# Will this change to a Trainium2 kernel pass its check?

The kernel runs 3 model parts in a row (starcoder3, gmlpb, pe) on the 8 cores of one Trainium2 chip. It is written with Tile and Bass and kept as a source tree under src/, which a build step joins into one file. The check builds it, runs it in the instruction-level simulator with the race detector on, and compares the outputs with a reference. The source before the change passes.

## The change

~~~diff
--- a/src/gmlpb/layer.py
+++ b/src/gmlpb/layer.py
@@ -2,8 +2,9 @@
 from src.common.order import section
 from src.common.root import Output
 from src.common.setup import turn_vectors
-from src.gmlpb import features, loads, rows
+from src.gmlpb import features, loads, positions, rows
 from src.gmlpb.config import ROWS, TILES
+from src.pe import enter
 from src.pe import layer as pe_layer
 from src.pe.config import SCALE
 def vectors(k):
@@ -29,6 +30,8 @@
     meet.gather(all_.rearrange("p c t s -> p c (t s)"), stats, "R p f -> S p R f")
     late()
     features.values(k, b)
+    if b:
+        enter.tables(k)
     k.rest.fill("gm_stats")
     features.normalize(k, b)
     features.mix(k, b)
@@ -42,6 +45,7 @@
     outs = buffers(k, 0) + buffers(k, 1) + k.rest.buffers(range(3)) + [low.all[:]]
     with meeting(k, outs) as meet:
         block(k, 0, lambda: m["sc_y0"][0:ROWS, :], meet, lambda: low.send(meet))
+        positions.constants(k, 1)
         pe_layer.early_loads(k)
         rows.collect(k, 0, "gm_x")
         block(k, 1, lambda: m["gm_x"][:], meet, lambda: k.rest.send(meet, range(3)))
--- a/src/pe/attend.py
+++ b/src/pe/attend.py
@@ -4,9 +4,9 @@
 from src.common.weave import run as run_woven
 from src.common.weave import weave
 from src.pe.config import COLS, DIM, HEADS, P, TILES, TOKENS
-OUT = (4, 5)
+OUT = 4
 def query_tile(k, t, head):
-    m, dims, bank = k.mem, slice(DIM * head, DIM * head + DIM), OUT[t % 2]
+    m, dims, bank = k.mem, slice(DIM * head, DIM * head + DIM), OUT
     return Tile(
         query=lambda: m["pe_q"][dims, P * t : P * t + P],
         keys=lambda: m["pe_k"][dims, :],
@@ -20,7 +20,7 @@
 def run(k, extra):
     m = k.mem
     weights, turned = Ring([f"pe_p{i}" for i in range(3)]), Ring([f"pe_pT{i}" for i in range(3)])
-    att, banks = Attention(k, Ring([0, 1]), weights, turned, Ring([2, 3]), m["small"]), Ring([6, 7])
+    att, banks = Attention(k, Ring([0, 1]), weights, turned, Ring([2, 3]), m["small"]), Ring([5, 6, 7])
     parts = Parts(k, banks)
     def project(t, j, mixed):
         cols = slice(512 * j, 512 * j + 512)
@@ -31,7 +31,7 @@
         others = [lambda mixed, work=extra.pop(0): work(banks)] if extra else []
         return others + ([lambda mixed: project(t, one, mixed)] if 0 <= t < TILES else [])
     def mixed_out(t):
-        return m["pe_mix"][:, P * t : P * t + P], k.bank(OUT[t % 2])[:, 0:P]
+        return m["pe_mix"][:, P * t : P * t + P], k.bank(OUT)[:, 0:P]
     def everything():
         steps = [query_tile(k, t, head) for t in range(TILES) for head in range(HEADS)]
         mixed = yield from weave(k, att, steps, HEADS, mixed_out, pieces)
--- a/src/pe/layer.py
+++ b/src/pe/layer.py
@@ -24,7 +24,6 @@
         enter.norm(k)
         meet.gather_turned(m["pe_h"][:], m["pe_h_own"])
         y1.send(meet)
-    enter.tables(k)
     for one in (*before, y1):
         one.write()
     k.rest.fill("pe_h")
@@ -36,8 +35,8 @@
     with meeting(k, recv + [m["pe_h2"][:], high[0].all[:], *k.rest.buffers(range(3, 5))]) as meet:
         k.rest.send(meet, range(3, 5))
         attend.run(k, k.rest.pieces(3))
+        send_parts(k, meet)
         high[0].send(meet)
-        send_parts(k, meet)
         owned.base(k, 0, lambda cols: m["gm_y"][0:48, :])
         k.rest.fill("pe_parts")
         with section(k, "pe_mid"):
--- a/src/schedule.py
+++ b/src/schedule.py
@@ -15,8 +15,8 @@
     k.stream, k.side_stream = Stream(k, "sp", k.sp, 12), Stream(k, "act", k.act, 5)
     with k.tc.manual_schedule():
         program(k)
-GAPS = {"upA": 2, "low": 3, "gm_norm": 1, "gm_h": 3, "gm_stats": 2, "gm_parts": 2}
-GAPS |= {"pe_h": 4, "pe_qkv": 2, "pe_parts": 2, "pe_h2": 3}
+GAPS = {"upA": 1, "low": 3, "gm_norm": 1, "gm_h": 3, "gm_stats": 2, "gm_parts": 2}
+GAPS |= {"pe_h": 5, "pe_qkv": 2, "pe_parts": 2, "pe_h2": 3}
 def program(k):
     k.rest = Rest(k, GAPS)
     setup.matrices(k)
--- a/src/starcoder3/attend.py
+++ b/src/starcoder3/attend.py
@@ -4,10 +4,10 @@
 from src.common.weave import run as run_woven
 from src.common.weave import weave
 from src.starcoder3.config import COLS, HEADS, P, TILES, WINDOW_TILES
-OUT = (4, 5)
+OUT = 4
 def query_tile(k, t, head):
     m, first = k.mem, max(0, t - WINDOW_TILES + 1)
-    n, bank = t - first + 1, OUT[t % 2]
+    n, bank = t - first + 1, OUT
     return Tile(
         query=lambda: m["sc_q"][:, head, P * t : P * t + P],
         keys=lambda: m["sc_kT"][:, P * first : P * t + P],
@@ -27,7 +27,7 @@
         self.k, self.extra = k, []
         weights, turned = Ring([f"sc_p{i}" for i in range(3)]), Ring([f"sc_pT{i}" for i in range(3)])
         self.att = Attention(k, Ring([0, 1]), weights, turned, Ring([2, 3]), k.mem["small"])
-        self.banks = Ring([6, 7])
+        self.banks = Ring([5, 6, 7])
         self.parts = Parts(k, self.banks)
         steps = [query_tile(k, t, head) for t in range(TILES) for head in range(HEADS)]
         self.it = weave(k, self.att, steps, HEADS, self.mixed_out, self.pieces)
@@ -39,7 +39,7 @@
         work = [lambda mixed, j=j: project(self.k, self.parts, t, j, mixed[t]) for j in (first, first + 1)]
         return work + [self.extra.pop(0) for _ in range(min(2, len(self.extra)))]
     def mixed_out(self, t):
-        psum = self.k.bank(OUT[t % 2])[:, 0 : P * HEADS].rearrange("q (h t) -> q h t", h=HEADS)
+        psum = self.k.bank(OUT)[:, 0 : P * HEADS].rearrange("q (h t) -> q h t", h=HEADS)
         return self.k.mem["sc_mix"][:, :, P * t : P * t + P], psum
     def run(self, name, iterations):
         run_woven(self.k, name, self.att, self.banks, iterations, self.it)
--- a/src/starcoder3/layer.py
+++ b/src/starcoder3/layer.py
@@ -69,9 +69,9 @@
         gm_layer.vectors(k)
         up.blocks(k, A, 0)
         sum_b(k)
-        up.blocks(k, A, 1, range(2))
+        up.blocks(k, A, 1, range(3))
         residual.turn_and_send(k, B, meet, [0, 1, 6, 7])
-        up.blocks(k, A, 1, range(2, UP_BLOCKS))
+        up.blocks(k, A, 1, range(3, UP_BLOCKS))
         residual.add_bias(k, B, "b_down")
     k.stream.hold(["sc_recv4"])
     k.stream.send([loads.w_down(k, b) for b in range(3, UP_BLOCKS)])
@@ -99,8 +99,7 @@
         for b in range(2):
             gm_positions.transpose(k, b)
         k.rest.fill("upA")
-        for b in range(2):
-            gm_positions.constants(k, b)
+        gm_positions.constants(k, 0)
         for half in range(2):
             up.blocks(k, B, half)
         low_columns(k, B.tiles, meet)
~~~

## Review

The change moves constants, tables and sends, narrows the attention output to bank 4 and alters GAPS. Which files make up src, and how are they named?

~~~text
$ wc -l src/*
    1 src/NAME
  206 src/build.py
   27 src/common/arena.py
   54 src/common/attention.py
   10 src/common/collect.py
   28 src/common/consts.py
   40 src/common/exchange.py
   24 src/common/flip.py
   40 src/common/kern.py
   26 src/common/norm_rows.py
   47 src/common/order.py
   24 src/common/parts.py
   23 src/common/root.py
   25 src/common/rope.py
   12 src/common/rows.py
   45 src/common/setup.py
   11 src/common/softmax.py
   22 src/common/stream.py
   29 src/common/vectors.py
   33 src/common/weave.py
    6 src/gmlpb/config.py
   73 src/gmlpb/features.py
   48 src/gmlpb/layer.py
   38 src/gmlpb/loads.py
   43 src/gmlpb/plan.py
   39 src/gmlpb/positions.py
   28 src/gmlpb/rows.py
    7 src/main.py
   43 src/pe/attend.py
    8 src/pe/config.py
   34 src/pe/enter.py
   68 src/pe/layer.py
   18 src/pe/loads.py
   24 src/pe/mlp.py
   38 src/pe/owned.py
   42 src/pe/plan.py
   38 src/pe/qkv.py
   28 src/schedule.py
   19 src/shards.py
    3 src/stages.py
   49 src/starcoder3/attend.py
   22 src/starcoder3/config.py
   32 src/starcoder3/down.py
   32 src/starcoder3/kv.py
  109 src/starcoder3/layer.py
   42 src/starcoder3/ln1.py
   38 src/starcoder3/loads.py
   75 src/starcoder3/plan.py
   40 src/starcoder3/q.py
   43 src/starcoder3/residual.py
   52 src/starcoder3/rest.py
   21 src/starcoder3/up.py
 1927 total
~~~

The listing shows src/starcoder3/rest.py with 52 lines, likely the class Rest that takes GAPS in src/schedule.py. How does a gap count decide what fill emits and what remains for later?

~~~text
$ cat -n src/starcoder3/rest.py | sed -n '1,52p'
1	from src.common.order import Ring, section
2	from src.common.parts import Parts
3	from src.common.root import Output
4	from src.starcoder3 import down
5	from src.starcoder3.config import A, B, COLS, TILES
6	PIECES = COLS - 1
7	class Rest:
8	    def __init__(self, k, gaps):
9	        self.k, self.gaps, self.made, self.sent, self.summed, self.turn = k, gaps, 0, 0, 0, 0
10	    def fill(self, gap):
11	        n = self.gaps[gap]
12	        if not n:
13	            return
14	        k, groups = self.k, range(self.made, min(self.made + n, PIECES * TILES))
15	        if not groups:
16	            return self.sums(n)
17	        self.turn += 1
18	        with section(k, f"sc_rest{self.turn}"):
19	            parts = Parts(k, Ring([6, 7]), ("act",))
20	            for g in groups:
21	                down.group(k, parts, g // PIECES, 1 + g % PIECES)
22	            parts.banks.over(k)
23	        self.made = groups.stop
24	    def buffers(self, tiles):
25	        return [self.k.mem[f"sc_high_recv{t}"][:] for t in tiles]
26	    def send(self, meet, tiles):
27	        assert tiles.stop * PIECES <= self.made
28	        down.send(self.k, meet, "high", tiles)
29	        self.sent = tiles.stop
30	    def sums(self, n):
31	        k, last = self.k, PIECES if self.sent < TILES else 2 * PIECES
32	        steps = range(self.summed, min(self.summed + n, last))
33	        if not steps or self.sent < A.n:
34	            return
35	        with section(k, f"sc_sums{self.summed}"):
36	            banks = Ring([6, 7])
37	            for i in steps:
38	                down.high_rows(k, (A, B)[i // PIECES], 1 + i % PIECES, banks)
39	            banks.over(k)
40	        self.summed = steps.stop
41	    def pieces(self, n):
42	        steps = range(self.summed, self.summed + n)
43	        self.summed = steps.stop
44	        return [lambda banks, i=i: down.high_rows(self.k, (A, B)[i // PIECES], 1 + i % PIECES, banks) for i in steps]
45	    def output(self, tiles):
46	        k = self.k
47	        chunk = A if tiles.start < B.first else B
48	        def rows(t):
49	            first = 16 * (t - chunk.first)
50	            return k.mem[f"sc_x1{chunk.name}"][first : first + 16, :]
51	        out = k.outs[0][128 * tiles.start : 128 * tiles.stop, 512:]
52	        return Output(k, f"y0_high{tiles.start}", rows, 512 * COLS, out, tiles, 512)
~~~

The listing shows src/gmlpb/layer.py with 48 lines, where enter.tables and positions.constants now stand in the meeting. What else stands in block and in the layer around these two calls?

~~~text
$ cat -n src/gmlpb/layer.py | sed -n '1,48p'
1	from src.common.exchange import meeting
2	from src.common.order import section
3	from src.common.root import Output
4	from src.common.setup import turn_vectors
5	from src.gmlpb import features, loads, rows
6	from src.gmlpb.config import ROWS, TILES
7	from src.pe import layer as pe_layer
8	from src.pe.config import SCALE
9	def vectors(k):
10	    with section(k, "gm_vectors"):
11	        turn_vectors(k, 1, 5, scaled=[("pe_b_q", SCALE)])
12	def weights(k):
13	    for b in range(2):
14	        k.stream.send(loads.w_in(k, b) + loads.w_out(k, b) + [loads.positions(k, b)])
15	    k.stream.send(loads.late_biases(k))
16	def buffers(k, b):
17	    m = k.mem
18	    return [m[f"gm_h{b}"][:], m[f"gm_allstats{b}"][:]] + [m[f"gm_recv{b}{t}"][:] for t in range(TILES)]
19	def block(k, b, x, meet, late):
20	    m = k.mem
21	    rows.stats(k, b, x)
22	    k.rest.fill("gm_norm")
23	    rows.turn(k, b, x)
24	    meet.gather(m[f"gm_h{b}"][:], m["gm_h_own"][:], "R q b t -> S q b R t")
25	    rows.add_bias(k, b, x)
26	    k.rest.fill("gm_h")
27	    features.gates(k, b)
28	    stats, all_ = m["gm_stats"][:].rearrange("p t s -> p (t s)"), m[f"gm_allstats{b}"][:]
29	    meet.gather(all_.rearrange("p c t s -> p c (t s)"), stats, "R p f -> S p R f")
30	    late()
31	    features.values(k, b)
32	    k.rest.fill("gm_stats")
33	    features.normalize(k, b)
34	    features.mix(k, b)
35	    features.output(k, b)
36	    for t in range(TILES):
37	        meet.scatter_rows(m[f"gm_recv{b}{t}"][:], m[f"gm_part{t}"][:])
38	    k.rest.fill("gm_parts")
39	def run(k):
40	    m = k.mem
41	    low = Output(k, "y0_low", lambda t: m["sc_y0"][16 * t : 16 * t + 16, :], 512, k.outs[0][:, 0:512], range(5))
42	    outs = buffers(k, 0) + buffers(k, 1) + k.rest.buffers(range(3)) + [low.all[:]]
43	    with meeting(k, outs) as meet:
44	        block(k, 0, lambda: m["sc_y0"][0:ROWS, :], meet, lambda: low.send(meet))
45	        pe_layer.early_loads(k)
46	        rows.collect(k, 0, "gm_x")
47	        block(k, 1, lambda: m["gm_x"][:], meet, lambda: k.rest.send(meet, range(3)))
48	    return low
~~~

The printed lines show that Rest.fill at src/starcoder3/rest.py 10-23 takes gap counts cumulatively, and line 27 depends on made, lines 32 and 42 on summed. The listing shows src/starcoder3/layer.py with 109 lines, where the change moves up.blocks and positions.constants. What stands there from line 80 on, and where do low, upA and the constants stand?

~~~text
$ cat -n src/starcoder3/layer.py | sed -n '80,109p'
80	        gm_positions.permute(k, b)
81	def sum_b(k):
82	    with section(k, "sc_sumB"):
83	        sums = Ring([6, 7])
84	        for j in range(COLS):
85	            residual.collect_piece(k, B, j, sums)
86	        sums.over(k)
87	    residual.norm(k, B)
88	def low_columns(k, tiles, meet):
89	    with section(k, f"sc_low{tiles[0]}"):
90	        parts = Parts(k, Ring([4, 5, 6]))
91	        for t in tiles:
92	            down.group(k, parts, t, 0)
93	        parts.banks.over(k)
94	    down.send(k, meet, "low", tiles)
95	def mlp(k):
96	    m = k.mem
97	    with meeting(k, [m[f"sc_low_recv{t}"][:] for t in range(TILES)]) as meet:
98	        low_columns(k, A.tiles, meet)
99	        for b in range(2):
100	            gm_positions.transpose(k, b)
101	        k.rest.fill("upA")
102	        for b in range(2):
103	            gm_positions.constants(k, b)
104	        for half in range(2):
105	            up.blocks(k, B, half)
106	        low_columns(k, B.tiles, meet)
107	        k.rest.fill("low")
108	    with section(k, "sc_low"):
109	        k.over(down.low_rows(k, 7), 7, "sc_y0")
~~~

The listing shows src/starcoder3/plan.py with 75 lines, likely the memory placement of the first layer. At which offsets and for how long do the starcoder3 tiles live?

~~~text
$ cat -n src/starcoder3/plan.py | sed -n '1,75p'
1	from src.common.kern import BF16, F32
2	from src.starcoder3.config import A, B, CHUNKS, COLS, GROUPS, HALF, HEADS, KT, ROWS, TILES, TOKENS, UP_BLOCKS, WIDTH
3	SLOT = 6144
4	RA, RB, RC, RD, RE, RF, S = 0, 31232, 61952, 92672, 129536, 147968, 166400
5	def place(k, s):
6	    at = k.mem.place
7	    weights(at)
8	    first_norm(at)
9	    for i, c in enumerate(CHUNKS):
10	        at(f"sc_x1{c.name}", [c.rows, WIDTH], BF16, s + 6144 * i, ("start", "end"))
11	    s += 12288
12	    at("sc_bias_kv", [1, 512], BF16, s, ("start", "sc_kv"))
13	    places = {"bias0": s, "att": s + 4096, "mix": s + 16640, "h2own": s + 20480, "end": s + 24320}
14	    attention(at, places)
15	    for h in range(2):
16	        at(f"sc_h2A_own{h}", [128, HALF, A.rows], BF16, places["bias0"] + 2048 + 768 * h, ("sc_collectA", "sc_upA"))
17	        own = places["end"] + 3200 if h else places["h2own"] + 2560
18	        at(f"sc_h2B_own{h}", [128, HALF, B.rows], BF16, own, ("sc_collectA", "sc_upA"))
19	        at(f"sc_h2A{h}", [128, 8, HALF, A.rows], BF16, RA + 6400 * h, ("sc_collectA", "sc_upA"))
20	        at(f"sc_h2B{h}", [128, 8, HALF, B.rows], BF16, RA + 12800 + 9216 * h, ("sc_collectA", "sc_upB"))
21	    at("sc_hidA", [128, UP_BLOCKS, 256], BF16, places["att"], ("sc_upA", "gm_1"))
22	    at("sc_hidB", [128, UP_BLOCKS, 384], BF16, places["att"] + 3072, ("sc_upA", "pe_in"))
23	    at("sc_n2A", [A.rows, WIDTH], BF16, RB, ("sc_collectA", "sc_collectA"))
24	    at("sc_n2B", [48, WIDTH], BF16, RB + SLOT, ("sc_collectA", "sc_upA"))
25	    for t in range(TILES):
26	        at(f"sc_part{t}", [128, WIDTH], BF16, RB + SLOT * t, ("sc_att", "sc_att" if t < 2 else "sc_collectA"))
27	        at(f"sc_recv{t}", [128, WIDTH], BF16, RC + SLOT * t, ("sc_att", "sc_collectA"))
28	        at(f"sc_low_part{t}", [128, 512], BF16, RB + SLOT * t, ("sc_upB", "gm_0"))
29	        at(f"sc_low_recv{t}", [128, 512], BF16, RC + SLOT * t, ("sc_upA", "gm_0"))
30	        at(f"sc_high_part{t}", [128, 512 * (COLS - 1)], BF16, RB + SLOT * t + 1024, ("gm_0", "pe_in"))
31	        at(f"sc_high_recv{t}", [128, 512 * (COLS - 1)], BF16, RD + 5120 * t, ("gm_0", "end"))
32	    at("sc_affine", [128, 4, KT], F32, places["end"] + 2560, ("start", "sc_upA"))
33	    at("vec_rows1", [128, 128], BF16, places["end"] + 2944, ("start", "sc_upA"))
34	    at("sc_affine_raw", [128, 4, KT], BF16, RC + 4 * SLOT + 1280, ("start", "sc_ln1"))
35	    at("sc_y0", [ROWS, 512], BF16, places["end"], ("gm_0", "end"))
36	    return places
37	def weights(at):
38	    for g in range(4):
39	        at(f"sc_wk{g}", [128, 6, 256], BF16, RB + SLOT * g, ("start", "sc_kv"))
40	        at(f"sc_wv{g}", [128, 6, 256], BF16, RB + SLOT * g + 3072, ("start", "sc_kv"))
41	        at(f"sc_wq{g}", [128, 6, 384], BF16, RE + 4608 * g, ("start", "sc_q"))
42	        at(f"sc_wup{g}", [128, 6, 768], BF16, RD + 9216 * g, ("start", "sc_upB"))
43	    for h in range(HEADS):
44	        at(f"sc_wo{h}", [128, WIDTH], BF16, RF + SLOT * h, ("start", "sc_collectA"))
45	    for b in range(UP_BLOCKS):
46	        base, first = (RE, "sc_att") if b < 3 else (RF, "sc_upA")
47	        at(f"sc_wdown{b}", [128, WIDTH], BF16, base + SLOT * (b % 3), (first, "gm_1"))
48	def first_norm(at):
49	    at("sc_x", [ROWS, WIDTH], BF16, RC, ("start", "sc_ln1"))
50	    at("sc_n", [ROWS, WIDTH], BF16, RC + SLOT, ("start", "sc_ln1"))
51	    own, all_ = RC + 2 * SLOT, RA
52	    for g, n in enumerate(GROUPS):
53	        at(f"sc_h_own{g}", [128, n, ROWS], BF16, own, ("start", "sc_kv"))
54	        at(f"sc_h{g}", [128, 8, n, ROWS], BF16, all_ + 256 * (g == 3), ("start", "sc_q"))
55	        own, all_ = own + 160 * n, all_ + 1280 * n
56	    at("sc_k_rows", [ROWS, 256], BF16, RC + 2 * SLOT + 3840, ("start", "sc_kv"))
57	    at("sc_k_dup", [128, 8, ROWS], BF16, RC + 2 * SLOT + 4352, ("start", "sc_kv"))
58	    at("sc_v_dup", [ROWS, 8, 128], BF16, RC + 3 * SLOT, ("start", "sc_kv"))
59	    at("sc_rot_raw", [128, 2, TILES, 64], BF16, RC + 3 * SLOT + 2048, ("start", "sc_ln1"))
60	    at("vec_rows0", [128, 128], BF16, RC + 3 * SLOT + 4608, ("start", "sc_q"))
61	    at("sc_k_raw", [128, 8, ROWS], BF16, RC + 4 * SLOT, ("start", "sc_q"))
62	def attention(at, places):
63	    s = places["att"]
64	    at("sc_q", [128, HEADS, TOKENS], BF16, s, ("sc_q", "sc_att"))
65	    at("sc_kT", [128, TOKENS], BF16, s + 3840, ("sc_q", "sc_att"))
66	    at("sc_v", [128, TILES, 128], BF16, s + 5120, ("sc_kv", "sc_att"))
67	    for i in range(3):
68	        at(f"sc_p{i}", [128, 512], BF16, s + 6400 + 1024 * i, ("sc_att", "sc_att"))
69	        at(f"sc_pT{i}", [128, 512], BF16, s + 9472 + 1024 * i, ("sc_att", "sc_att"))
70	        at(f"sc_raw{i}", [128, 384], BF16, s + 6400 + 768 * i, ("sc_q", "sc_q"))
71	    for i in range(4):
72	        at(f"sc_turn{i}", [128, 384], BF16, s + 8704 + 768 * i, ("sc_q", "sc_q"))
73	    at("sc_mix", [128, HEADS, TOKENS], BF16, places["mix"], ("sc_att", "sc_collectA"))
74	    at("sc_cos", [128, TOKENS], BF16, places["h2own"], ("start", "sc_q"))
75	    at("sc_sin", [128, TOKENS], BF16, places["h2own"] + 1280, ("start", "sc_q"))
~~~

The listing shows src/gmlpb/plan.py with 43 lines, likely the placement of gm tiles. Which tiles stand there, and where do those of the moved positions.constants lie?

~~~text
$ cat -n src/gmlpb/plan.py | sed -n '1,43p'
1	from src.common.kern import BF16, F32
2	from src.gmlpb.config import KT, OWN, ROWS, TILES
3	from src.starcoder3.plan import RA, RB, RC, RD, SLOT
4	def place(k, places):
5	    at, end = k.mem.place, places["end"]
6	    for b in range(2):
7	        last = f"gm_{b}"
8	        slot, wide, small = RC + SLOT * b + 1024, RC + SLOT * (2 + b) + 1024, RC + SLOT * 4 + 1024
9	        at(f"gm_wg{b}", [128, KT, OWN], BF16, slot, ("sc_upA", last))
10	        at(f"gm_wv{b}", [128, KT, OWN], BF16, slot + 1536, ("sc_upA", last))
11	        at(f"gm_wout{b}0", [128, 512], BF16, slot + 3072, ("sc_upA", last))
12	        at(f"gm_wout{b}1", [64, 512], BF16, slot + 4096, ("sc_upA", last))
13	        at(f"gm_wposT{b}", [128, TILES, 512], BF16, wide, ("sc_upA", last))
14	        at(f"gm_c{b}1", [64, 512], BF16, wide + 4096, ("sc_upA", last))
15	        at(f"gm_c{b}0", [128, 512], BF16, small + 1024 * b, ("sc_upA", last))
16	        at(f"gm_rowsum{b}", [1, 512], BF16, small + 2048 + 1024 * b, ("sc_upA", "gm_1"))
17	        at(f"gm_wpos{b}", [128, TILES, 512], BF16, RB + SLOT * (3 + b) + 1024, ("sc_upA", "sc_upB"))
18	    for b in range(2):
19	        at(f"gm_bg{b}", [1, OWN], BF16, end + 1024 + 384 * b, ("start", "gm_1"))
20	        at(f"gm_bs{b}", [1, OWN], BF16, end + 1792 + 384 * b, ("start", "gm_1"))
21	        at(f"gm_bo{b}", [ROWS, 512], BF16, places["bias0"] + 1024 * b, ("sc_upA", "gm_1"))
22	        at(f"gm_wperm{b}", [128, TILES, 512], BF16, RB + SLOT * (0 if b == 0 else 2) + 1024, ("sc_upA", "sc_upB"))
23	        at(f"gm_bp{b}", [1, 512], BF16, RB + SLOT * (3 + b) + 5120, ("sc_upA", "sc_upB"))
24	    low, high = RA, RA + 12800
25	    at("gm_h0", [128, KT, 8, ROWS], BF16, low, ("gm_0", "gm_1"))
26	    at("gm_h1", [128, KT, 8, ROWS], BF16, RD + 25600, ("gm_0", "gm_1"))
27	    at("gm_v", [128, TILES, OWN], BF16, low + 4096, ("gm_0", "gm_1"))
28	    at("gm_n", [128, TILES, OWN], BF16, low + 5632, ("gm_0", "gm_1"))
29	    at("gm_u0", [128, 512], BF16, low + 7168, ("gm_0", "gm_1"))
30	    at("gm_u1", [64, 512], BF16, low + 8192, ("gm_0", "gm_1"))
31	    at("gm_z0", [128, 512], BF16, low + 9216, ("gm_0", "gm_1"))
32	    at("gm_z1", [64, 512], BF16, low + 10240, ("gm_0", "gm_1"))
33	    at("gm_stats", [128, TILES, 6], F32, low + 11264, ("gm_0", "gm_1"))
34	    at("gm_allstats0", [128, 8, TILES, 6], F32, low + 11360, ("gm_0", "gm_1"))
35	    at("gm_allstats1", [128, 8, TILES, 6], F32, RD + 33792, ("gm_0", "gm_1"))
36	    at("gm_x", [ROWS, 512], F32, high, ("gm_0", "gm_1"))
37	    at("gm_rows_n", [ROWS, 512], BF16, high + 2048, ("gm_0", "gm_1"))
38	    at("gm_h_own", [128, KT, ROWS], BF16, high + 3072, ("gm_0", "gm_1"))
39	    for t in range(TILES):
40	        at(f"gm_part{t}", [128, 512], BF16, high + 3584 + 1024 * t, ("gm_0", "gm_1"))
41	        at(f"gm_recv0{t}", [128, 512], BF16, high + 7680 + 1024 * t, ("gm_0", "gm_1"))
42	        at(f"gm_recv1{t}", [128, 512], BF16, RD + 29696 + 1024 * t, ("gm_0", "gm_1"))
43	    at("gm_y", [ROWS, 512], BF16, high + 16384, ("gm_1", "end"))
~~~

The listing shows src/gmlpb/positions.py with 39 lines, which holds permute, transpose and constants. Which tiles, engines and PSUM banks does constants use for block 1?

~~~text
$ cat -n src/gmlpb/positions.py | sed -n '1,39p'
1	from src.common.flip import flip
2	from src.common.order import Ring, section
3	from src.gmlpb.config import BLOCKS, P, TILES
4	def permute(k, b):
5	    m = k.mem
6	    with section(k, f"gm_permute{b}"):
7	        for q in range(TILES):
8	            out = m[f"gm_wperm{b}"][:, q, :].rearrange("q (c t p) -> q c t p", t=TILES, p=16)
9	            raw = m[f"gm_wpos{b}"][:, q, :].rearrange("q (t c p) -> q c t p", t=TILES, p=16)
10	            k.POOL.mark(k.pool.tensor_copy(out, raw))
11	def transpose(k, b):
12	    m = k.mem
13	    with section(k, f"gm_transpose{b}"):
14	        banks, lines = Ring([4, 5]), ((k.ACT, k.act.copy), (k.DVE, k.dve.tensor_copy))
15	        for q in range(TILES):
16	            bank = banks.take(k.PE)
17	            blocks = [m[f"gm_wperm{b}"][:, q, P * t : P * t + P] for t in range(TILES)]
18	            view, turned = flip(k, bank, blocks, m["ident"][:], P)
19	            line, copy = lines[q % 2]
20	            line.wait(turned)
21	            banks.free(line.mark(copy(m[f"gm_wposT{b}"][:, :, P * q : P * q + P], view)))
22	        banks.over(k)
23	def constants(k, b):
24	    m = k.mem
25	    with section(k, f"gm_constants{b}"):
26	        sums = k.bank(4)[0:1, :]
27	        for t in range(TILES):
28	            last = k.pe.matmul(sums, m["ones"][:, 0:1], m[f"gm_wposT{b}"][:, t, :], start=t == 0, stop=t == TILES - 1)
29	        k.ACT.wait(k.PE.mark(last))
30	        row = m[f"gm_rowsum{b}"]
31	        ready = k.ACT.mark(k.act.copy(row[:], sums))
32	        k.over(ready, 4)
33	        k.PE.wait(ready)
34	        for i, (first, size) in enumerate(BLOCKS):
35	            psum = k.bank(5 + i)[0:size, :]
36	            k.pe.matmul(psum, m[f"gm_bs{b}"][:, first : first + size], row[:], start=True, stop=False)
37	            last = k.PE.mark(k.pe.matmul(psum, m["ones"][0:1, 0:size], m[f"gm_bp{b}"][:], start=False, stop=True))
38	            k.ACT.wait(last)
39	            k.over(k.ACT.mark(k.act.copy(m[f"gm_c{b}{i}"][:], psum)), 5 + i, f"gm_c{b}{i}")
~~~

The lines show constants at src/gmlpb/positions.py 37 reading gm_bp1, placed at src/gmlpb/plan.py 23 until sc_upB, in the slot of sc_high_part4 (src/starcoder3/plan.py 30); this is an overlap hazard. The listing shows src/common/order.py with 47 lines, which likely defines section and Ring. How are bank handovers between sections and rings ordered?

~~~text
$ cat -n src/common/order.py | sed -n '1,47p'
1	from contextlib import contextmanager
2	class Line:
3	    def __init__(self, k, engine, name):
4	        self.k, self.engine, self.count = k, engine, 0
5	        self.sem = k.tc.alloc_semaphore(name)
6	    def mark(self, instruction):
7	        instruction.then_inc(self.sem, 1)
8	        self.count += 1
9	        return self, self.count, self.k.section_id
10	    def wait(self, *points):
11	        for point in points:
12	            if isinstance(point, list):
13	                self.wait(*point)
14	            elif point and point[2] == self.k.section_id:
15	                self.engine.wait_ge(point[0].sem, point[1])
16	    def wait_own(self):
17	        self.engine.wait_ge(self.sem, self.count)
18	class Ring:
19	    def __init__(self, buffers):
20	        self.buffers, self.credit, self.turn, self.at = list(buffers), [None] * len(buffers), 0, 0
21	    def take(self, writer):
22	        self.at = self.turn % len(self.buffers)
23	        self.turn += 1
24	        writer.wait(self.credit[self.at])
25	        return self.buffers[self.at]
26	    def free(self, points, at=None):
27	        self.credit[self.at if at is None else at] = points
28	    def over(self, k):
29	        for name, points in zip(self.buffers, self.credit):
30	            if points:
31	                k.over(points, name)
32	@contextmanager
33	def section(k, name):
34	    k.section_id += 1
35	    for line in k.lines:
36	        line.count = 0
37	    k.touched, k.listed, done = {}, {}, {}
38	    with k.tc.tile_critical(name=name, done=done):
39	        yield
40	        for name, tensor in k.touched.items():
41	            points = k.listed.get(name) or [(line, line.count) for line in k.lines if line.count]
42	            for point in points:
43	                done.setdefault((point[0].sem, point[1]), []).append(tensor[:])
44	        for line in k.lines:
45	            if line.count:
46	                done.setdefault((line.sem, line.count), [])
47	    k.touched = k.listed = None
~~~

The listing shows src/common/attention.py with 54 lines, where Tile and Attention are likely defined. How are the output banks acquired, written and released across heads and tiles?

~~~text
$ cat -n src/common/attention.py | sed -n '1,54p'
1	from src.common.flip import flip
2	from src.common.softmax import exponent, scale_rows
3	class Tile:
4	    def __init__(self, query, keys, masks, value, n, out, bank, last):
5	        self.query, self.keys, self.masks, self.value, self.n = query, keys, masks, value, n
6	        self.out, self.bank, self.last = out, bank, last
7	class Attention:
8	    def __init__(self, k, scores, weights, turned, banks, small):
9	        self.k, self.scores, self.weights, self.turned, self.banks, self.small = k, scores, weights, turned, banks, small
10	        self.count, self.out_credit = 0, {}
11	    def begin(self, tile):
12	        k, width, keys = self.k, 128 * tile.n, tile.keys()
13	        scores = k.bank(self.scores.take(k.PE))[:, 0:width]
14	        view = scores if len(keys.shape) == 2 else scores.rearrange("q (t c p) -> q t c p", c=8, p=16)
15	        last = k.pe.matmul(view, tile.query(), keys, start=True, stop=not tile.masks)
16	        for i, (at, mask) in enumerate(tile.masks):
17	            cols = scores[:, 128 * at : 128 * at + 128]
18	            last = k.pe.matmul(cols, k.mem["ident"][:], k.mem[mask][:], start=False, stop=i == len(tile.masks) - 1)
19	        tile.slot, at = self.count % len(self.weights.buffers), 2 * (self.count % 8)
20	        self.count += 1
21	        top, tile.total = self.small[:, at : at + 1], lambda: self.small[:, at + 1 : at + 2]
22	        free = self.weights.credit[tile.slot]
23	        tile.exp = exponent(k, self.p(tile), scores, top, tile.total(), k.PE.mark(last), free)
24	        self.scores.free(tile.exp)
25	    def p(self, tile):
26	        return self.k.mem[self.weights.buffers[tile.slot]][:, 0 : 128 * tile.n]
27	    def middle(self, tile):
28	        tile.scaled = scale_rows(self.k, self.p(tile), tile.total(), tile.exp)
29	    def turn(self, tile, on_act):
30	        k, p = self.k, self.p(tile)
31	        bank = self.banks.take(k.PE)
32	        k.PE.wait(tile.scaled)
33	        blocks = [p[:, 128 * j : 128 * j + 128] for j in range(tile.n)]
34	        view, turned = flip(k, bank, blocks, k.mem["ident"][:], 128)
35	        self.weights.credit[tile.slot] = turned
36	        line, copy = (k.ACT, k.act.copy) if on_act else (k.DVE, k.dve.tensor_copy)
37	        tile.turned = self.turned.take(line)
38	        tile.turned_at = self.turned.at
39	        line.wait(turned)
40	        tile.ready = line.mark(copy(self.pT(tile), view))
41	        self.banks.free(tile.ready)
42	    def pT(self, tile):
43	        return self.k.mem[tile.turned][:, 0 : 128 * tile.n].rearrange("p (n w) -> p n w", w=128)
44	    def product(self, tile):
45	        k, pT = self.k, self.pT(tile)
46	        k.PE.wait(tile.ready, self.out_credit.get(tile.bank))
47	        for j in range(tile.n):
48	            last = k.pe.matmul(tile.out(), tile.value(j), pT[:, j, :], start=j == 0, stop=j == tile.n - 1)
49	        tile.done = k.PE.mark(last)
50	        self.turned.credit[tile.turned_at] = tile.done
51	        return tile.done
52	    def over(self):
53	        for ring in (self.scores, self.weights, self.turned, self.banks):
54	            ring.over(self.k)
~~~

The listing shows src/common/weave.py with 33 lines, which both attend files use. In which order do the last head, the mixed_out copy and the next tile's first matmul stand?

~~~text
$ cat -n src/common/weave.py | sed -n '1,33p'
1	from src.common.order import section
2	def weave(k, att, steps, heads, mixed_out, pieces, act_turns=lambda i: i % 3 == 2):
3	    mixed, n = {}, len(steps)
4	    for i in range(n + 2):
5	        work = list(pieces(i))
6	        for following in ([steps[0]] if i == 0 else []) + steps[i + 1 : i + 2]:
7	            att.begin(following)
8	        if i < n:
9	            att.middle(steps[i])
10	        for piece in work[: len(work) // 2]:
11	            piece(mixed)
12	        if 0 < i <= n:
13	            att.turn(steps[i - 1], act_turns(i))
14	        for piece in work[len(work) // 2 :]:
15	            piece(mixed)
16	        if i > 1:
17	            before = steps[i - 2]
18	            done = att.product(before)
19	            if before.last:
20	                u = (i - 2) // heads
21	                out, psum = mixed_out(u)
22	                k.ACT.wait(done)
23	                mixed[u] = att.out_credit[before.bank] = k.ACT.mark(k.act.copy(out, psum))
24	        yield i
25	    return mixed
26	def run(k, name, att, banks, iterations, it):
27	    with section(k, name):
28	        for _ in range(iterations):
29	            next(it)
30	        att.over()
31	        banks.over(k)
32	        for bank, point in att.out_credit.items():
33	            k.over(point, bank)
~~~

Attention.product at src/common/attention.py 46 waits for out_credit of its bank. The fills call down.group and down.high_rows, and the attention of pe takes high_rows as extra pieces on the ring of three banks. Which banks, tiles and engines do these functions use, and which part tile does a group write?

~~~text
$ cat -n src/starcoder3/down.py | sed -n '1,32p'
1	from src.common.collect import add_parts, shifted
2	from src.common.kern import OP
3	from src.starcoder3.config import A, B, CHUNKS, COLS, P, ROWS, UP_BLOCKS
4	def group(k, parts, t, j, ready=None):
5	    m, chunk = k.mem, A if t < B.first else B
6	    hid, at = m[f"sc_hid{chunk.name}"], P * (t - chunk.first)
7	    pairs = [(hid[:, b, at : at + P], m[f"sc_wdown{b}"][:, 512 * j : 512 * j + 512]) for b in range(UP_BLOCKS)]
8	    if j == 0:
9	        parts.group(f"sc_low_part{t}", m[f"sc_low_part{t}"][:], pairs, ready)
10	    else:
11	        out = m[f"sc_high_part{t}"][:, 512 * (j - 1) : 512 * j]
12	        parts.group(f"sc_high_part{t}", out, pairs, ready)
13	def send(k, meet, which, tiles):
14	    for t in tiles:
15	        meet.scatter_rows(k.mem[f"sc_{which}_recv{t}"][:], k.mem[f"sc_{which}_part{t}"][:])
16	def low_rows(k, bank):
17	    m, cols = k.mem, slice(0, 512)
18	    received = [m[f"sc_low_recv{t}"][:] for t in range(5)]
19	    residual = [(shifted(k, c.rows, 16 * c.first, ROWS), m[f"sc_x1{c.name}"][:, cols]) for c in CHUNKS]
20	    psum, summed = add_parts(k, bank, received, ROWS, residual)
21	    k.DVE.wait(summed)
22	    return k.DVE.mark(k.dve.tensor_copy(m["sc_y0"][:], psum))
23	def high_rows(k, chunk, j, banks):
24	    m, rows, cols, bank = k.mem, chunk.rows, slice(512 * j, 512 * j + 512), banks.take(k.PE)
25	    x1 = m[f"sc_x1{chunk.name}"]
26	    received = [m[f"sc_high_recv{t}"][:, 512 * (j - 1) : 512 * j] for t in chunk.tiles]
27	    psum, summed = add_parts(k, bank, received, rows, [])
28	    k.DVE.wait(summed)
29	    point = k.DVE.mark(k.dve.tensor_tensor(x1[:, cols], psum, x1[:, cols], OP.add))
30	    banks.free(point)
31	    return point
32	assert COLS == 6
~~~

The change calls up.blocks for chunk A with range(3) and range(3, UP_BLOCKS) around turn_and_send for B on banks 0, 1, 6 and 7. Which banks and section names does up.blocks use, and does it depend on the split?

~~~text
$ cat -n src/starcoder3/up.py | sed -n '1,21p'
1	from src.common.kern import ACT
2	from src.common.order import section
3	from src.common.rows import by_tile, natural
4	from src.starcoder3.config import HALF, KT, P, UP_BLOCKS
5	def half_block(k, chunk, half, b):
6	    m, psum = k.mem, k.bank(b)[:, 0 : chunk.size]
7	    for i in range(HALF):
8	        kt, h = HALF * half + i, m[f"sc_h2{chunk.name}{half}"]
9	        w = m[f"sc_wup{kt // 6}"][:, kt % 6, P * b : P * b + P]
10	        product = k.pe.matmul(by_tile(psum), w, natural(h[:, :, i, :], 0, chunk.n), start=kt == 0, stop=kt == KT - 1)
11	    product = k.PE.mark(product)
12	    if half:
13	        k.ACT.wait(product)
14	        hid = m[f"sc_hid{chunk.name}"][:, b, :]
15	        done = k.ACT.mark(k.act.activation(hid, psum, ACT.Gelu_apprx_tanh, bias=k.vec("sc_b_up", b), scale=1.0))
16	        k.over(done, b)
17	    return product
18	def blocks(k, chunk, half, which=range(UP_BLOCKS)):
19	    with section(k, f"sc_up{chunk.name}{half}{which.start}"):
20	        for b in which:
21	            half_block(k, chunk, half, b)
~~~

src/starcoder3/up.py 6 keeps partial sums of A in banks 0 to 5, and the new range(3) frees more than turn_and_send needs. gmlpb/rows.py, owned.py and the add_parts helper stay unread. Does the changed kernel pass the check?

## Verdict

1. Both attentions now use one output bank. Tiles alternated between banks 4 and 5. Now weave.py 23 sets out_credit for bank 4 at the copy, and attention.py 46 makes the next product wait for it inside a section; across sections order.py 38-43 reports bank 4. The copy stands ahead of that product, so no cycle shows. high_rows takes and frees its bank per piece, so three banks serve.
2. up.py 6-16 holds A's sums in banks 0 to 5. sum_b takes 6 and 7; turn_and_send takes 0, 1, 6, 7, finished by range(3).
3. constants(1) after block 0 reads gm_bp1 past its planned life, at RB+4*SLOT+5120. sc_high_part4 covers RB+4*SLOT+1024 to +6144. Its first writer is group 20; 1+3+8=12 groups are made by then, so the bytes are still the bias. This weighs most and comes out sound.
4. GAPS: 12+1+3=16 made covers the 15 sent; 16+2+2+5=25 covers the last send.

Forecast: passes.

## The check

~~~text
tile_stack_starcoder3_gmlpb_pe.py: 50 modules, 1774 lines
Relative error of output 0 in the simulator: 5.283e-03
Relative error of output 1 in the simulator: 7.853e-03
Relative error of output 2 in the simulator: 8.303e-03
1 passed
~~~

## What the pass rests on

The changed kernel passes, as forecast. The read of gm_bp1 after block 0 outlives the planned life at src/gmlpb/plan.py 23, and another slot could put it under an early group. Which order of stages does src/stages.py give, so that such a place is free by plan?

~~~text
$ cat -n src/stages.py | sed -n '1,3p'
1	STAGES = """start sc_ln1 sc_kv sc_q sc_att sc_collectA sc_upA sc_upB gm_0 gm_1
2	pe_in pe_att pe_mid pe_mlp end""".split()
3	WHEN = {name: i for i, name in enumerate(STAGES)}
~~~

Group 4 of the fills writes columns 2048 to 2559 of sc_high_part0 by src/starcoder3/down.py 11, at RB+5120. Which lines of src place other tiles in RB, so that gm_bp1 could stand at RB+5120 during sc_upA to sc_upB?

~~~text
$ grep -rnE '\bRB\b' src
src/starcoder3/plan.py:4:RA, RB, RC, RD, RE, RF, S = 0, 31232, 61952, 92672, 129536, 147968, 166400
src/starcoder3/plan.py:23:    at("sc_n2A", [A.rows, WIDTH], BF16, RB, ("sc_collectA", "sc_collectA"))
src/starcoder3/plan.py:24:    at("sc_n2B", [48, WIDTH], BF16, RB + SLOT, ("sc_collectA", "sc_upA"))
src/starcoder3/plan.py:26:        at(f"sc_part{t}", [128, WIDTH], BF16, RB + SLOT * t, ("sc_att", "sc_att" if t < 2 else "sc_collectA"))
src/starcoder3/plan.py:28:        at(f"sc_low_part{t}", [128, 512], BF16, RB + SLOT * t, ("sc_upB", "gm_0"))
src/starcoder3/plan.py:30:        at(f"sc_high_part{t}", [128, 512 * (COLS - 1)], BF16, RB + SLOT * t + 1024, ("gm_0", "pe_in"))
src/starcoder3/plan.py:39:        at(f"sc_wk{g}", [128, 6, 256], BF16, RB + SLOT * g, ("start", "sc_kv"))
src/starcoder3/plan.py:40:        at(f"sc_wv{g}", [128, 6, 256], BF16, RB + SLOT * g + 3072, ("start", "sc_kv"))
src/gmlpb/plan.py:3:from src.starcoder3.plan import RA, RB, RC, RD, SLOT
src/gmlpb/plan.py:17:        at(f"gm_wpos{b}", [128, TILES, 512], BF16, RB + SLOT * (3 + b) + 1024, ("sc_upA", "sc_upB"))
src/gmlpb/plan.py:22:        at(f"gm_wperm{b}", [128, TILES, 512], BF16, RB + SLOT * (0 if b == 0 else 2) + 1024, ("sc_upA", "sc_upB"))
src/gmlpb/plan.py:23:        at(f"gm_bp{b}", [1, 512], BF16, RB + SLOT * (3 + b) + 5120, ("sc_upA", "sc_upB"))
~~~

The constants of block 1 are expected once in src/gmlpb/layer.py and those of block 0 once in src/starcoder3/layer.py after the change. Where do the calls of constants and of fill stand in the changed source?

~~~text
$ grep -rnE 'constants\(|\.fill\(|GAPS' src
src/starcoder3/layer.py:101:        k.rest.fill("upA")
src/starcoder3/layer.py:102:        gm_positions.constants(k, 0)
src/starcoder3/layer.py:106:        k.rest.fill("low")
src/pe/layer.py:29:    k.rest.fill("pe_h")
src/pe/layer.py:32:    k.rest.fill("pe_qkv")
src/pe/layer.py:41:        k.rest.fill("pe_parts")
src/pe/layer.py:50:        k.rest.fill("pe_h2")
src/schedule.py:18:GAPS = {"upA": 1, "low": 3, "gm_norm": 1, "gm_h": 3, "gm_stats": 2, "gm_parts": 2}
src/schedule.py:19:GAPS |= {"pe_h": 5, "pe_qkv": 2, "pe_parts": 2, "pe_h2": 3}
src/schedule.py:21:    k.rest = Rest(k, GAPS)
src/gmlpb/layer.py:23:    k.rest.fill("gm_norm")
src/gmlpb/layer.py:27:    k.rest.fill("gm_h")
src/gmlpb/layer.py:35:    k.rest.fill("gm_stats")
src/gmlpb/layer.py:41:    k.rest.fill("gm_parts")
src/gmlpb/layer.py:48:        positions.constants(k, 1)
src/gmlpb/positions.py:23:def constants(k, b):
~~~

The stages end sc_upA and sc_upB before gm_0, and RB+5120 to RB+6144 is free in both, since gm_wperm0 ends at RB+5120 and sc_n2A ends in sc_collectA. If gm_bp1 stands there, under group 4, does the late constants call still find its bias?

The moved constants(k, 1) reads gm_bp1 after block 0, past the planned end in sc_upB. Its safety rests on the slot: RB+4*SLOT+5120 lies under sc_high_part4, whose group 24 comes after that read. In slot 0 the same bytes belong to sc_high_part0 and group 4, which gm_norm of block 0 makes (upA 1, low 3, then group 4). The arena should accept both places. Without the late slot, the matmul at src/gmlpb/positions.py 37 should meet bytes last written through sc_high_part0 and fail as a bad read.

~~~diff
--- a/src/gmlpb/plan.py
+++ b/src/gmlpb/plan.py
@@ -20,7 +20,7 @@
         at(f"gm_bs{b}", [1, OWN], BF16, end + 1792 + 384 * b, ("start", "gm_1"))
         at(f"gm_bo{b}", [ROWS, 512], BF16, places["bias0"] + 1024 * b, ("sc_upA", "gm_1"))
         at(f"gm_wperm{b}", [128, TILES, 512], BF16, RB + SLOT * (0 if b == 0 else 2) + 1024, ("sc_upA", "sc_upB"))
-        at(f"gm_bp{b}", [1, 512], BF16, RB + SLOT * (3 + b) + 5120, ("sc_upA", "sc_upB"))
+        at(f"gm_bp{b}", [1, 512], BF16, RB + SLOT * (3 if b == 0 else 0) + 5120, ("sc_upA", "sc_upB"))
     low, high = RA, RA + 12800
     at("gm_h0", [128, KT, 8, ROWS], BF16, low, ("gm_0", "gm_1"))
     at("gm_h1", [128, KT, 8, ROWS], BF16, RD + 25600, ("gm_0", "gm_1"))
~~~

The build should accept the plan; the run likely stops with a bad read, in which a PE matmul of gm_constants1 finds gm_bp1 potentially conflicting with sc_high_part0. No race detector name and no deadlock is expected.

~~~text
tile_stack_starcoder3_gmlpb_pe.py: 50 modules, 1774 lines
E   concourse.bass_interp.WorkerFailure: Worker process crashed during simulation: 1 (exit code 1), 2 (exit code 1), 3 (exit code 1), 4 (exit code 1), 5 (exit code 1), 6 (exit code 1), 7 (exit code 1), 8 (exit code 1)
E   Worker 1 raised RuntimeError: Attempt to read data for sbuf tensor timed_kernel/gm_bp1_244 (id: 155) accessed memory that's potentially conflicting with
E     - timed_kernel/sc_high_part0_187 (debug: Some(OpDebugInfo(OpDebugInfoData { op_name: None, tensorizer_id: None, filename: Some("tile_stack_starcoder3_gmlpb_pe.py"), lineno: Some(31), bass_funcname: Some("common_arena__Arena.place"), kernel_name: Some("test_tile_stack_starcoder3_gmlpb_pe:timed_kernel"), 
E    [len(self.mem_ids) = 228]
E   caused by RuntimeError: in instruction I-5351: OpDebugInfo(OpDebugInfoData { op_name: None, tensorizer_id: None, filename: Some("tile_stack_starcoder3_gmlpb_pe.py"), lineno: Some(693), bass_funcname: Some("gmlpb_positions__constants"), kernel_name: Some("test_tile_stack_starcoder3_gmlpb_pe:timed_kernel"), 
E   (The other workers' errors are in this exception's `raised`, and on stderr.)
1 failed
~~~

## Why

In src/gmlpb/layer.py the changed kernel calls positions.constants(k, 1) after block 0, so gm_bp1 is read beyond sc_upB, its planned end in src/gmlpb/plan.py. Its place, RB+4*SLOT+5120, lies under sc_high_part4, whose bytes there are written by group 24; by that call the fills have made 1+3+1+3+2+2=12 groups, 0 to 11. The try moved gm_bp1 to RB+5120, under sc_high_part0, where group 4 is made in block 0's gm_norm. The build accepted it, and the run stopped in constants with gm_bp1 potentially conflicting with sc_high_part0. The runs do not isolate the single output bank, the tables' move, the up.blocks split, the GAPS counts or the order of sends.

In these runs constants(k, 1) held where its read of gm_bp1 preceded the group writing those bytes, and failed where that group came first.

Read before the verdict: src/starcoder3/rest.py:1-52, src/gmlpb/layer.py:1-48, src/starcoder3/layer.py:80-109, src/starcoder3/plan.py:1-75, src/gmlpb/plan.py:1-43, src/gmlpb/positions.py:1-39, src/common/order.py:1-47, src/common/attention.py:1-54, src/common/weave.py:1-33, src/starcoder3/down.py:1-32, src/starcoder3/up.py:1-21.
